# Will this change to a Trainium2 kernel pass its check?

The kernel runs 3 model parts in a row (w2v, aftf, olmo1) on the 8 cores of one Trainium2 chip. It is written with Tile and Bass and kept as a source tree under src/, which a build step joins into one file. The check builds it, runs it in the instruction-level simulator with the race detector on, and compares the outputs with a reference. The source before the change passes.

## The change

~~~diff
--- a/src/schedule.py
+++ b/src/schedule.py
@@ -51,6 +51,7 @@
         project.columns(K, A)
         gather(K, "hA_d", "hA_s")
         attend.steps(K, both, 4)
+        warm.run(K, 24)
         fold = olmo1_fold.Fold(K, 0)
         olmo1_fold.steps(K, fold, 10)
         mlp.run(K, A, range(4), loads=aftf_load.vectors(K) + aftf_load.early(K))
@@ -76,10 +77,10 @@
         near.flip(K)
         olmo1_fold.steps(K, fold)
         warm.run(K, 12)
-        mix.run(K, aftf_load.late(K))
+        mix.run(K, aftf_load.late(K) + olmo1_load.gate_up(K, "up11"))
         scatter(K, "mix2_d", "mix2_s")
         mlp.run(K, B, (0, 1))
-        project.matmuls(K, P, olmo1_load.gate_up(K, "up10", "up11"))
+        project.matmuls(K, P, olmo1_load.gate_up(K, "up10"))
         project.norm(K, P)
         mlp.run(K, B, (2,))
         for p in (C, D):
@@ -97,19 +98,21 @@
         finish.run(K, C, ("stg2", 2))
         stores.send_stripes(K, a["y0_root"], w2v.A.stripes, a["yA"])
         olmo1_enter.run(K, a["y2"])
-        mlp.run(K, B, downs=(5, 6), loads=olmo1_load.down(K, "dn00", "dn01"))
+        mlp.run(K, B, downs=(5, 6))
         olmo1_enter.columns(K)
         z3 = gather(K, "z3_d", "z3_s", later=True)
         mlp.run(K, B, downs=(7,))
         mlp.run(K, D, range(4))
         down.residual(K)
         olmo1_fold.steps(K, fold)
+        warm.run(K, 20)
         z3()
         scatter(K, "pB_d0", "pB_s0")
         scatter(K, "pB_d1", "pB_s1")
     names = ("p2_1_d0", "p2_1_d1", "p3_d0", "p3_d1", "y0_root", "y1_root", "y2_root0", "y2_root1")
     with exchange.round_of(K, 8, *names):
-        for q in range(4):
+        gateup.quarter(K, 0, olmo1_load.down(K, "dn00", "dn01"))
+        for q in range(1, 4):
             gateup.quarter(K, q)
         load_(K, "olmo1_3", olmo1_load.down(K, "dn10", "dn11"))
         stores.store(K, *stores.stripe_moves(K, a["y0_root"], w2v.A.stripes))
@@ -118,21 +121,19 @@
         scatter(K, "p2_1_d1", "p2_1_s1")
         finish.run(K, B)
         stores.send_stripes(K, a["y0_root"], w2v.B.stripes, a["yB"])
-        for c in range(2):
+        for c in range(4):
             down.part(K, c)
-        scatter(K, "p3_d0", "p3_s0")
+            if c % 2:
+                scatter(K, f"p3_d{c // 2}", f"p3_s{c // 2}")
         stores.store(K, *stores.stripe_moves(K, a["y0_root"], w2v.B.stripes))
+        down.total(K, 0)
+        stores.send_rows(K, a["y2_root0"], a["y3"][:, 0:1024])
         finish.run(K, D)
         stores.send_stripes(K, a["y1_root"], ((0, 1), (256, 1)), a["y2"])
-        for c in range(2, 4):
-            down.part(K, c)
-        scatter(K, "p3_d1", "p3_s1")
-        stores.store(K, *((K.outs[1][:, c : c + 512], a["y1_root"][:, c : c + 512]) for c in (0, 512)))
-        for h in range(2):
-            down.total(K, h)
-            stores.send_rows(K, a[f"y2_root{h}"], a["y3"][:, 1024 * h : 1024 * h + 1024])
-    for h in range(2):
-        stores.store(K, (K.outs[2][:, 1024 * h : 1024 * h + 1024], a[f"y2_root{h}"][:, :]))
+        down.total(K, 1)
+        stores.send_rows(K, a["y2_root1"], a["y3"][:, 1024:2048])
+    stores.store(K, (K.outs[2][:, 0:1024], a["y2_root0"][:, :]), *((K.outs[1][:, c : c + 512], a["y1_root"][:, c : c + 512]) for c in (0, 512)))
+    stores.store(K, (K.outs[2][:, 1024:2048], a["y2_root1"][:, :]))
 def gather(K, dst, src, later=False):
     return exchange.gather(K, K.A[dst][:, :, :], K.A[src][:, :, :], later)
 def scatter(K, dst, src, later=False):
~~~

## Review

The change moves the load of up11, dn00 and dn01, reorders the parts of down and adds warm runs. In which order does schedule.py run the sections, loads and exchanges around the changed lines?

~~~text
$ cat -n src/schedule.py | sed -n '1,70p'
1	from src.aftf import enter, mix, near
2	from src.aftf import groups as aftf_groups
3	from src.aftf import load as aftf_load
4	from src.aftf import plan as aftf_plan
5	from src.common import arena, consts, exchange, finish, mlp, project, stores, warm
6	from src.common.context import Kernel
7	from src.olmo1 import down, gateup
8	from src.olmo1 import enter as olmo1_enter
9	from src.olmo1 import fold as olmo1_fold
10	from src.olmo1 import load as olmo1_load
11	from src.olmo1 import plan as olmo1_plan
12	from src.w2v import attend, load, qkv
13	from src.w2v import enter as w2v_enter
14	from src.w2v import config as w2v
15	from src.w2v import plan as w2v_plan
16	from src.w2v.groups import GROUP
17	PLAN = {**consts.PLAN, **w2v_plan.PLAN, **aftf_plan.PLAN, **olmo1_plan.PLAN}
18	def run(tc, ins, outs):
19	    nc = tc.nc
20	    with nc.sbuf_tensor("arena", [128, arena.SIZE // 4], arena.F32) as slab:
21	        K = Kernel(tc, ins, outs, arena.Arena(nc, slab, PLAN))
22	        with tc.manual_schedule():
23	            stages(K)
24	def stages(K):
25	    a, load_ = K.A, K.stream.issue
26	    A, B, (C, D), P = GROUP["A"], GROUP["B"], aftf_groups.STRIPES, aftf_groups.PROJECT
27	    load_(K, "first", load.first(K))
28	    K.read_rank()
29	    load.norm_vectors(K)
30	    consts.make(K)
31	    load_(K, "heads", load.entered(K) + load.heads(K) + aftf_load.positions(K) + load.kept(K))
32	    load.other_vectors(K)
33	    with exchange.round_of(K, 6, "h0_1", "mixA_d", "mixB_d", "hA_d", "pA_d0", "pA_d1"):
34	        load.cast(K, 0, 16)
35	        w2v_enter.run(K)
36	        gather(K, "h0_1", "h0_s")
37	        load.biases(K)
38	        load.cast(K, 16, 39)
39	        near.weigh(K)
40	        qkv.run(K, 0, load.second(K) + olmo1_load.vectors(K) + olmo1_load.gate_up(K, "up00", "up01"))
41	        load.residual(K)
42	        qkv.run(K, 1, olmo1_load.gate_up(K, "gate00"))
43	        load_(K, "olmo1_0", olmo1_load.gate_up(K, "gate01"))
44	        both = attend.Attend(K, (w2v.A, w2v.B))
45	        attend.steps(K, both, 12)
46	        scatter(K, "mixA_d", "mixA_s")
47	        olmo1_load.cast(K)
48	        attend.steps(K, both, 4)
49	        project.matmuls(K, A)
50	        project.norm(K, A)
51	        project.columns(K, A)
52	        gather(K, "hA_d", "hA_s")
53	        attend.steps(K, both, 4)
54	        fold = olmo1_fold.Fold(K, 0)
55	        olmo1_fold.steps(K, fold, 10)
56	        mlp.run(K, A, range(4), loads=aftf_load.vectors(K) + aftf_load.early(K))
57	        mlp.run(K, A, downs=range(4))
58	        scatter(K, "pA_d0", "pA_s0")
59	        mlp.run(K, A, downs=range(4, 8))
60	        pA = scatter(K, "pA_d1", "pA_s1", later=True)
61	        attend.steps(K, both, 5)
62	        olmo1_fold.steps(K, fold, 5)
63	        pA()
64	        scatter(K, "mixB_d", "mixB_s")
65	        aftf_load.cast(K)
66	    with exchange.round_of(K, 5, "x1_d", "hB_d", "mix2_d", "h2_d0", "h2_d1"):
67	        finish.run(K, A, ("stg2", 0))
68	        enter.run(K, a["yA"])
69	        project.matmuls(K, B)
70	        project.columns(K, aftf_groups.ENTER)
~~~

The rest of the changed region lies in the second half. What do lines 71 to 139 of schedule.py hold, in order?

~~~text
$ cat -n src/schedule.py | sed -n '71,139p'
71	        x1 = gather(K, "x1_d", "x1_s", later=True)
72	        project.norm(K, B)
73	        project.columns(K, B)
74	        x1()
75	        gather(K, "hB_d", "hB_s")
76	        near.flip(K)
77	        olmo1_fold.steps(K, fold)
78	        warm.run(K, 12)
79	        mix.run(K, aftf_load.late(K))
80	        scatter(K, "mix2_d", "mix2_s")
81	        mlp.run(K, B, (0, 1))
82	        project.matmuls(K, P, olmo1_load.gate_up(K, "up10", "up11"))
83	        project.norm(K, P)
84	        mlp.run(K, B, (2,))
85	        for p in (C, D):
86	            project.columns(K, p)
87	            gather(K, p.hd, p.h)
88	        mlp.run(K, B, (3,), (0, 1))
89	        fold = olmo1_fold.Fold(K, 1)
90	        olmo1_fold.steps(K, fold, 8)
91	    with exchange.round_of(K, 6, "p2_0_d0", "p2_0_d1", "z3_d", "pB_d0", "pB_d1", "y0_root"):
92	        mlp.run(K, C, range(4), range(4), loads=olmo1_load.gate_up(K, "gate10", "gate11"))
93	        scatter(K, "p2_0_d0", "p2_0_s0")
94	        mlp.run(K, C, downs=range(4, 8))
95	        scatter(K, "p2_0_d1", "p2_0_s1")
96	        mlp.run(K, B, downs=(2, 3, 4), beside=fold, every=2)
97	        finish.run(K, C, ("stg2", 2))
98	        stores.send_stripes(K, a["y0_root"], w2v.A.stripes, a["yA"])
99	        olmo1_enter.run(K, a["y2"])
100	        mlp.run(K, B, downs=(5, 6), loads=olmo1_load.down(K, "dn00", "dn01"))
101	        olmo1_enter.columns(K)
102	        z3 = gather(K, "z3_d", "z3_s", later=True)
103	        mlp.run(K, B, downs=(7,))
104	        mlp.run(K, D, range(4))
105	        down.residual(K)
106	        olmo1_fold.steps(K, fold)
107	        z3()
108	        scatter(K, "pB_d0", "pB_s0")
109	        scatter(K, "pB_d1", "pB_s1")
110	    names = ("p2_1_d0", "p2_1_d1", "p3_d0", "p3_d1", "y0_root", "y1_root", "y2_root0", "y2_root1")
111	    with exchange.round_of(K, 8, *names):
112	        for q in range(4):
113	            gateup.quarter(K, q)
114	        load_(K, "olmo1_3", olmo1_load.down(K, "dn10", "dn11"))
115	        stores.store(K, *stores.stripe_moves(K, a["y0_root"], w2v.A.stripes))
116	        mlp.run(K, D, downs=range(8))
117	        scatter(K, "p2_1_d0", "p2_1_s0")
118	        scatter(K, "p2_1_d1", "p2_1_s1")
119	        finish.run(K, B)
120	        stores.send_stripes(K, a["y0_root"], w2v.B.stripes, a["yB"])
121	        for c in range(2):
122	            down.part(K, c)
123	        scatter(K, "p3_d0", "p3_s0")
124	        stores.store(K, *stores.stripe_moves(K, a["y0_root"], w2v.B.stripes))
125	        finish.run(K, D)
126	        stores.send_stripes(K, a["y1_root"], ((0, 1), (256, 1)), a["y2"])
127	        for c in range(2, 4):
128	            down.part(K, c)
129	        scatter(K, "p3_d1", "p3_s1")
130	        stores.store(K, *((K.outs[1][:, c : c + 512], a["y1_root"][:, c : c + 512]) for c in (0, 512)))
131	        for h in range(2):
132	            down.total(K, h)
133	            stores.send_rows(K, a[f"y2_root{h}"], a["y3"][:, 1024 * h : 1024 * h + 1024])
134	    for h in range(2):
135	        stores.store(K, (K.outs[2][:, 1024 * h : 1024 * h + 1024], a[f"y2_root{h}"][:, :]))
136	def gather(K, dst, src, later=False):
137	    return exchange.gather(K, K.A[dst][:, :, :], K.A[src][:, :, :], later)
138	def scatter(K, dst, src, later=False):
139	    return exchange.scatter(K, K.A[dst][:, :, :], K.A[src][:, :, :], later)
~~~

schedule.py lines 82, 100 and 112 to 135 hold the old order: up11 at line 82, dn00 and dn01 at line 100, the four quarters at lines 112 and 113. Which tiles do down.part, down.total and down.residual read and write?

~~~text
$ cat -n src/olmo1/down.py | sed -n '1,43p'
1	from src.common.section import section
2	def part(K, ch):
3	    nc, a = K.nc, K.A
4	    out = a[f"p3_s{ch // 2}"]
5	    with section(K, f"down_olmo1_{ch}") as s:
6	        for half, (clock, copy) in enumerate(((s.dve, nc.vector.tensor_copy), (s.act, nc.scalar.copy))):
7	            ps = a.bank(2 * half + ch % 2)
8	            for n in range(2):
9	                cols = slice(512 * ch + 128 * (2 * half + n), 512 * ch + 128 * (2 * half + n) + 128)
10	                for j in range(8):
11	                    dn, hid = a[f"dn{j // 4}{j // 2 % 2}"], a[f"hid3_s{j // 2}"]
12	                    step = nc.tensor.matmul(ps[:, 256 * n : 256 * n + 256], lhsT=dn[:, j % 2, cols], rhs=hid[:, j % 2, :], start=j == 0, stop=j == 7)
13	                    s.last(s.pe, dn, hid)
14	            clock.wait(s.pe.tick(step))
15	            c = 128 * (ch % 2) + 64 * half
16	            dst = out[:, :, c : c + 64].rearrange("p s (n t) -> p n s t", n=2)
17	            s.free(clock.tick(copy(dst, ps.rearrange("p (n s t) -> p n s t", n=2, s=8))), out, a.pair[half])
18	def residual(K):
19	    nc, a = K.nc, K.A
20	    ps = a.half(6)[:, 0:256]
21	    with section(K, "residual_olmo1") as s:
22	        for n in range(8):
23	            step = nc.tensor.transpose(ps[:, 32 * n : 32 * n + 32], a["y2"][0:32, 128 * n : 128 * n + 128], a["ident"][0:32, 0:32])
24	        s.act.wait(s.pe.tick(step))
25	        s.act.tick(nc.scalar.copy(a["y1T"][:, :], ps))
26	        s.last(s.pe, a["y2"], a["ident"])
27	        s.last(s.act, a["y1T"], a.pair[3])
28	def total(K, h):
29	    nc, a = K.nc, K.A
30	    parts, res, yT, y, ident = a[f"p3_d{h}"], a["y1T"], a[f"y3T{h}"], a["y3"], a["ident"]
31	    with section(K, f"total_olmo1_{h}") as s:
32	        ps, rows = a.bank(4)[:, 0:256], a.half(6)[0:32, :]
33	        nc.tensor.matmul(ps, lhsT=ident[:, :], rhs=res[:, :], start=True, stop=False)
34	        for r in range(8):
35	            step = nc.tensor.matmul(ps, lhsT=ident[:, :], rhs=parts[:, r, :], start=False, stop=r == 7)
36	        s.dve.wait(s.pe.tick(step))
37	        s.pe.wait(s.dve.tick(nc.vector.tensor_copy(yT[:, :], ps)))
38	        for n in range(8):
39	            step = nc.tensor.transpose(rows[:, 128 * n : 128 * n + 128], yT[:, 32 * n : 32 * n + 32], ident[:, :])
40	        s.dve.wait(s.pe.tick(step))
41	        s.dve.tick(nc.vector.tensor_copy(y[:, 1024 * h : 1024 * h + 1024], rows))
42	        s.last(s.pe, parts, res, ident, yT)
43	        s.last(s.dve, y, a.pair[2], a.pair[3])
~~~

Where in the arena does olmo1/plan.py place up10, up11, gate10, gate11, dn00, dn01 and the p3 tiles?

~~~text
$ cat -n src/olmo1/plan.py | sed -n '1,23p'
1	from src.common.types import BF16, F32
2	KB = 1024
3	AT = {"gate00": 0, "gate01": 8, "up00": 46, "up01": 54, "gate10": 16, "gate11": 54, "up10": 8, "up11": 54}
4	SPAN = {"gate00": (2, 15), "up00": (2, 15), "gate01": (2, 8), "up01": (2, 8), "gate10": (11, 16), "up10": (9, 16), "gate11": (13, 15), "up11": (9, 12)}
5	DOWN = {"dn00": (70, 13), "dn01": (78, 13), "dn10": (165, 16), "dn11": (26, 16)}
6	PLAN = {
7	    **{n: (o * KB, (128, 8, 512), BF16, *SPAN[n]) for n, o in AT.items()},
8	    **{n: (o * KB, (128, 2, 2048), BF16, since, 17) for n, (o, since) in DOWN.items()},
9	    **{f"ft0{i}": ((16 + i) * KB, (128, 512), BF16, 6, 8) for i in range(3)},
10	    **{f"ft1{i}": ((102 + i) * KB, (128, 512), BF16, 9, 15) for i in range(3)},
11	    "z3_s": (67 * KB, (128, 8, 32), BF16, 15, 16),
12	    "z3_d": (135 * KB, (128, 8, 256), BF16, 11, 16),
13	    **{f"hid3_s{q}": ((62 + q) * KB, (128, 2, 256), BF16, 16, 17) for q in range(4)},
14	    "sg0": (193 * KB, (128, 256), F32, 16, 16),
15	    "sg1": (194 * KB, (128, 256), F32, 16, 16),
16	    "y1T": (66 * KB, (128, 256), BF16, 15, 17),
17	    **{f"p3_s{h}": ((102, 114)[h] * KB, (128, 8, 256), BF16, 17, 17) for h in range(2)},
18	    **{f"p3_d{h}": ((127 + 4 * h) * KB, (128, 8, 256), BF16, 16, 17) for h in range(2)},
19	    **{f"y3T{h}": ((67 * KB + 512, 66 * KB + 512)[h], (128, 256), BF16, 17, 17) for h in range(2)},
20	    "y3": (121 * KB, (32, 2048), BF16, 17, 17),
21	    "vec3": (197 * KB + 320, (128, 16), F32, 0, 15),
22	    "vec3_b": (197 * KB + 384, (128, 16), BF16, 0, 5),
23	}
~~~

How does section keep the clocks and the waits between sections?

~~~text
$ cat -n src/common/section.py | sed -n '1,40p'
1	from contextlib import contextmanager
2	ENGINES = ("tensor", "scalar", "vector", "gpsimd")
3	def whole(t):
4	    return t[tuple(slice(None) for _ in t.shape)]
5	class Clock:
6	    def __init__(self, section, engine, sem):
7	        self.section, self.engine, self.sem, self.n, self.seen = section, engine, sem, 0, {}
8	    def tick(self, step):
9	        step.then_inc(self.sem, 1)
10	        self.n += 1
11	        return self, self.n
12	    def wait(self, *marks):
13	        for clock, n in marks:
14	            if clock.section is self.section and self.seen.get(clock, 0) < n:
15	                self.seen[clock] = n
16	                self.engine.wait_ge(clock.sem, n)
17	class Section:
18	    def __init__(self, nc, sems, done):
19	        self.done, self.at_end, self.loads = done, {}, {}
20	        self.sp = Clock(self, nc.sync, None)
21	        self.clocks = [Clock(self, getattr(nc, e), sem) for e, sem in zip(ENGINES, sems)]
22	        self.pe, self.act, self.dve, self.pool = self.clocks
23	    def free(self, mark, *tensors):
24	        self.done.setdefault((mark[0].sem, mark[1]), []).extend(map(whole, tensors))
25	    def last(self, clock, *tensors):
26	        for t in tensors:
27	            self.at_end[clock, t.name] = t
28	    def close(self):
29	        for (clock, _), t in self.at_end.items():
30	            self.free((clock, clock.n), t)
31	        for c in self.clocks:
32	            if c.n:
33	                self.done.setdefault((c.sem, c.n), [])
34	@contextmanager
35	def section(K, name):
36	    done = {}
37	    with K.nc.named_scope(name), K.tc.tile_critical(name=name, done=done):
38	        s = Section(K.nc, K.sems, done)
39	        yield s
40	        s.close()
~~~

How does fold use the tiles gate11 and up11, and does it take them in an order that the earlier load of up11 could disturb?

~~~text
$ cat -n src/olmo1/fold.py | sed -n '1,35p'
1	from src.common.section import section
2	from src.common.types import ALU
3	class Fold:
4	    def __init__(self, K, c):
5	        self.K, self.c, self.i, self.scaled, self.added = K, c, 0, [], []
6	        self.todo = [(w, k) for w in ("up", "gate") for k in range(8)]
7	    def into(self, s, _):
8	        self.s = s
9	    def step(self):
10	        if self.i < len(self.todo):
11	            self.scaled.append(self.scale(*self.todo[self.i]))
12	        if 0 < self.i <= len(self.todo):
13	            self.add(*self.todo[self.i - 1])
14	        self.i += 1
15	    def scale(self, w, k):
16	        s, a, nc = self.s, self.K.A, self.K.nc
17	        high, g, t = a[f"{w}{self.c}1"], a["vec3"], a[f"ft{self.c}{self.i % 3}"]
18	        s.last(s.dve, high, g, t)
19	        s.dve.wait(*self.added[-2:-1])
20	        return s.dve.tick(nc.vector.tensor_scalar(out=t[:, :], in0=high[:, k, :], scalar1=g[:, 8 + k : 9 + k], scalar2=None, op0=ALU.mult))
21	    def add(self, w, k):
22	        s, a, nc = self.s, self.K.A, self.K.nc
23	        low, g, t = a[f"{w}{self.c}0"], a["vec3"], a[f"ft{self.c}{(self.i - 1) % 3}"]
24	        s.dve.wait(self.scaled[self.i - 1])
25	        s.last(s.dve, low, g, t)
26	        self.added.append(s.dve.tick(nc.vector.scalar_tensor_tensor(out=low[:, k, :], in0=low[:, k, :], scalar=g[:, k : k + 1], in1=t[:, :], op0=ALU.mult, op1=ALU.add)))
27	def steps(K, fold, n=None):
28	    left = len(fold.todo) + 1 - fold.i
29	    n = left if n is None else min(n, left)
30	    if not n:
31	        return
32	    with section(K, f"fold{fold.c}{fold.i}") as s:
33	        fold.into(s, None)
34	        for _ in range(n):
35	            fold.step()
~~~

Which PSUM bank does warm.run write, and does it release or wait for that bank?

~~~text
$ cat -n src/common/warm.py | sed -n '1,8p'
1	from src.common.section import section
2	def run(K, n):
3	    with section(K, "warm") as s:
4	        ident = K.A["ident"]
5	        for _ in range(n):
6	            step = K.nc.tensor.matmul(K.A.bank(7)[:, 0:128], lhsT=ident[:, :], rhs=ident[:, :], start=True, stop=True)
7	        s.pe.tick(step)
8	        s.last(s.pe, ident, K.A.pair[3])
~~~

warm.py line 6 writes bank 7 of pair 3. Hazards: A, warm (new line 54) in attend's bank; B, up11 over up01; C, section semaphores; D, part 2, part 3 and total 0 before finish D; E, order of sends and stores. For A, does attend hold pair 3 between its steps?

~~~text
$ cat -n src/w2v/attend.py | sed -n '1,80p'
1	from src.common.section import section
2	from src.common.types import ACTF, ALU, AX
3	from src.w2v.config import BLOCK
4	def units(g, b):
5	    q0, n = g.spans[b]
6	    return [(g, b, e, q0 + 128 * i, 128 * i) for i in range(n // 128) for e in range(2)] + [(g, b, None, q0 + n - 64, n - 64)]
7	def pieces(g, b):
8	    q, end = g.spans[b][0], sum(g.spans[b])
9	    while q < end:
10	        stop = min(end, (q // 256 + 1) * 256)
11	        yield q - g.spans[b][0], q // 256, q % 256 // 32, (stop - q) // 32
12	        q = stop
13	class Attend:
14	    def __init__(self, K, groups):
15	        self.K, self.s, self.i = K, None, 0
16	        self.todo = [u for g in groups for b in range(2) for u in units(g, b)]
17	        self.exps, self.scaled, self.flipped, self.copied, self.mixed = [], [], [], [], []
18	    def into(self, s, flips):
19	        assert len(self.flipped) == len(self.copied) or self.flipped[-1][1] in flips, "transposes wait in a bank that is given up"
20	        self.s, self.flips = s, flips
21	    def ends(self, i):
22	        return 0 <= i < len(self.todo) and (i + 1 == len(self.todo) or self.todo[i + 1][:2] != self.todo[i][:2])
23	    def step(self):
24	        K, s, i, n = self.K, self.s, self.i, len(self.todo)
25	        if 0 <= i - 4 < n:
26	            self.copied.append(copy(K, s, self.todo[i - 4], i - 4, *self.flipped[i - 4]))
27	        if i < n:
28	            self.exps.append(weigh(K, s, self.todo[i], i, self.exps[-2:-1], [m for m, _ in self.flipped[i - 4 : i - 3]]))
29	        if 0 <= i - 3 < n:
30	            n_free = len(self.flips) - 1
31	            bank = self.flips[(i - 3) % len(self.flips)]
32	            self.flipped.append(flip(K, s, i - 3, bank, self.scaled[i - 3], self.copied[-1 - n_free : -n_free or None]))
33	        if 0 <= i - 1 < n:
34	            self.scaled.append(scale(K, s, i - 1, self.exps[i - 1]))
35	        if self.ends(i - 4):
36	            self.mixed.append(mix(K, s, *self.todo[i - 4][:2], self.copied[-2:], self.mixed[-1:]))
37	        self.i += 1
38	def weigh(K, s, unit, i, pair_free, p_free):
39	    nc, a = K.nc, K.A
40	    g, b, e, q0, _ = unit
41	    q, kT, pair, p, att = a["q" + g.name], a["kT"], a.pair[i % 2], a[f"p{i % 4}"], a["att1"]
42	    st = att[:, i, :]
43	    s.pe.wait(*pair_free)
44	    for half in range(2):
45	        c = BLOCK * b + 320 * half
46	        for e1 in (0, 1) if e is None else (e,):
47	            rows = slice(64 * e1, 64 * e1 + 64)
48	            out, cols = (pair[rows, half, 0:320], slice(q0, q0 + 64)) if e is None else (pair[:, half, 0:320], slice(q0, q0 + 128))
49	            step = nc.tensor.matmul(out, lhsT=q[rows, cols], rhs=kT[rows, c : c + 320], start=True, stop=True)
50	    s.dve.wait(s.pe.tick(step))
51	    top = s.dve.tick(nc.vector.tensor_reduce(out=st[:, 0:1], in_=pair[:, :, 0:320], axis=AX.XY, op=ALU.max, negate=True))
52	    s.act.wait(top, *p_free)
53	    out = p[:, :].rearrange("p (h c) -> p h c", h=2)
54	    s.last(s.pe, q, kT)
55	    s.last(s.act, pair, att, p)
56	    return s.act.tick(nc.scalar.activation(out=out, in_=pair[:, :, 0:320], func=ACTF.Exp, bias=st[:, 0:1], scale=1.0, accum_out=st[:, 1:2]))
57	def scale(K, s, i, ready):
58	    nc, p, att = K.nc, K.A[f"p{i % 4}"], K.A["att1"]
59	    st = att[:, i, :]
60	    s.dve.wait(ready)
61	    s.dve.wait(s.dve.tick(nc.vector.reciprocal(st[:, 2:3], st[:, 1:2])))
62	    s.last(s.dve, p, att)
63	    return s.dve.tick(nc.vector.tensor_scalar(out=p[:, :], in0=p[:, :], scalar1=st[:, 2:3], scalar2=None, op0=ALU.mult))
64	def flip(K, s, i, bank, ready, bank_free):
65	    nc, p, ps = K.nc, K.A[f"p{i % 4}"], K.A.half(bank)
66	    s.pe.wait(ready, *bank_free)
67	    for r in range(5):
68	        step = nc.tensor.transpose(ps[:, 128 * r : 128 * r + 128], p[:, 128 * r : 128 * r + 128], K.A["ident"][:, :])
69	    s.last(s.pe, p, K.A["ident"], K.A.pair[bank // 2])
70	    return s.pe.tick(step), bank
71	def copy(K, s, unit, i, ready, bank):
72	    nc, a = K.nc, K.A
73	    _, b, e, _, c = unit
74	    cols = a.half(bank)[:, 0:640].rearrange("p (r t) -> p r t", r=5)
75	    clock, put = (s.dve, nc.vector.tensor_copy) if i % 4 == 3 else (s.act, nc.scalar.copy)
76	    clock.wait(ready)
77	    for e1 in (0, 1) if e is None else (e,):
78	        pT, n = a[f"pT{2 * b + e1}"], 64 if e is None else 128
79	        step = put(pT[:, :, c : c + n], cols[:, :, 64 * e1 : 64 * e1 + 64] if e is None else cols)
80	        s.last(clock, pT, a.pair[bank // 2])
~~~

attend.py lines 25 to 32 copy unit i-4 but transpose unit i-3, so while units remain, one transposed unit can wait in a bank when a section ends (the assert at line 19 allows for it). Which bank does attend.steps name, and is it bank 7 or another bank of pair 3, which warm marks?

~~~text
$ cat -n src/w2v/attend.py | sed -n '80,101p'
80	        s.last(clock, pT, a.pair[bank // 2])
81	    return clock.tick(step)
82	def mix(K, s, g, b, ready, bank_free):
83	    nc, a, n = K.nc, K.A, g.spans[b][1]
84	    out, mixed = a.bank(5)[:, 0:n], a[f"mix{g.name}_s"]
85	    s.pe.wait(*ready, *bank_free)
86	    for r in range(5):
87	        for e in range(2):
88	            rows, pT = slice(64 * e, 64 * e + 64), a[f"pT{2 * b + e}"]
89	            step = nc.tensor.matmul(out[rows, :], lhsT=a["v"][:, 5 * b + r, rows], rhs=pT[:, r, 0:n], start=r == 0, stop=r == 4)
90	            s.last(s.pe, pT, a["v"])
91	    s.dve.wait(s.pe.tick(step))
92	    for c, h, s0, ns in pieces(g, b):
93	        step = nc.vector.tensor_copy(mixed[:, s0 : s0 + ns, 32 * h : 32 * h + 32], out[:, c : c + 32 * ns].rearrange("p (s i) -> p s i", i=32))
94	    s.last(s.dve, mixed, a.pair[2])
95	    return s.dve.tick(step)
96	def steps(K, attend, n):
97	    with section(K, f"attend{attend.i}") as s:
98	        attend.into(s, (4, 6))
99	        for _ in range(n):
100	            attend.step()
101	    assert len(attend.copied) == len(attend.flipped) or attend.flipped[-1][1] == 4, "only bank 4 is kept during a pause"
~~~

attend.steps names banks 4 and 6; after 20 steps the last transposed index is 16, term 16 mod 2 = 0, so bank 4 is kept, in pair 2, while warm writes bank 7. For hazards B and C, what do the docs pages say of the done argument of tile_critical (section.py line 37), of its semaphores across sections, and of the memory its accesses are ordered on?

~~~text
$ grep -rnE 'tile_critical|critical section|done=|`done`' docs
(library or docs, not printed)
~~~

The grep pointed to docs/trainium-docs/programming-models/02-tile.md lines 118 to 160: values under done count from the section's entry. For hazard C, which rule holds for a semaphore shared by sections, and for a listed tile read by a later section?

~~~text
$ cat -n docs/trainium-docs/programming-models/02-tile.md | sed -n '116,166p'
(library or docs, not printed)
~~~

Line 157 answers: for a semaphore listed under done, Tile raises the body's own wait_ge of a constant value by the count at entry, and an increment that the core itself makes in the body is held until the previous section's count is reached; by line 153, code after the section that depends on what the body does with a listed tile is held for that tile's value. That serves hazard C. For hazard B, line 154 says of tensors that alloc_sbuf_tensor_at put on common bytes under different names (handles that the kernel builds itself excepted) that Tile orders their accesses in ordinary code and across the boundary of a section with done. For hazard D, which PSUM banks and tiles does finish.run use, which part 2, part 3 and total 0 now precede?

~~~text
$ cat -n src/common/finish.py | sed -n '1,20p'
1	from src.common.section import section
2	from src.common.types import ALU
3	def run(K, p, stats=None):
4	    nc, a, T = K.nc, K.A, p.T
5	    x, y, rows = a[p.x], a[p.y], slice(p.at, p.at + T)
6	    with section(K, f"finish_{p.y}{p.at}") as s:
7	        for half in range(2):
8	            ps, cols = a.bank(2 * half), slice(512 * half, 512 * half + 512)
9	            pd = a[f"{p.pd}{half}"]
10	            for j in range(4):
11	                for r in range(8):
12	                    mm = nc.tensor.matmul(ps[rows, 128 * j : 128 * j + 128], lhsT=pd[:, r, T * j : T * j + T], rhs=a["ident"][:, :], start=r == 0, stop=r == 7)
13	            s.dve.wait(s.pe.tick(mm))
14	            done = s.dve.tick(nc.vector.tensor_tensor(out=y[rows, cols], in0=x[rows, cols], in1=ps[rows, :], op=ALU.add))
15	            if stats:
16	                s.dve.wait(done)
17	                s.dve.tick(nc.vector.bn_stats(out=a[stats[0]][rows, stats[1], 2 + 6 * half : 8 + 6 * half], in_=y[rows, cols]))
18	                s.last(s.dve, a[stats[0]])
19	            s.last(s.pe, pd, a["ident"])
20	        s.last(s.dve, x, y, a.pair[0], a.pair[1])
~~~

finish.py lines 8, 14 and 20 use banks 0 and 2, y, x and pairs 0 and 1, all listed, while total 0 uses banks 4 and 6. The tracking of sends inside Tile was not read and stays open for hazard E. Does the changed kernel pass the check?

## Verdict

1. The change loads up11 in mix and dn00, dn01 in gateup quarter 0, adds two warm runs, and puts part 2, part 3 and total 0 before finish D.
2. A, warm: attend pauses after 20 steps with index 16 in bank 4 (attend.py 31, 96 to 101). Warm writes bank 7 and lists pair 3, so bank 4 survives.
3. B, up11 at 54 KB: up01 is read in fold 0 steps 0 to 7, inside the section at schedule.py line 55. By line 154 of the page, Tile orders accesses to such aliases (alloc_sbuf_tensor_at, different names, no handle built by the kernel) in ordinary code and across the boundary of a section with done. Fold 1 reads up11 in its 8 steps at line 90, before gate11 loads.
4. C, semaphores: values under done count from section entry, and an increment that the core itself makes in the body on a listed semaphore is held until the previous section's count is reached.
5. D, order: parts and finish D use pairs 0 and 1, total uses pairs 2 and 3, each listed.
6. E, sends: eight transfers remain; total 0 needs p3_d0, scattered earlier. The y1_root store follows its send. Tile's tracking of the sends was not read: open, weighed as small, because y2 stores had that form before.

Forecast: passes.

## The check

~~~text
tile_stack_w2v_aftf_olmo1.py: 37 modules, 1235 lines
Relative error of output 0 in the simulator: 3.564e-03
Relative error of output 1 in the simulator: 4.761e-03
Relative error of output 2 in the simulator: 5.818e-03
1 passed
~~~

## What the pass rests on

The change passed, with errors of 3.564e-03, 4.761e-03 and 5.818e-03. The run does not show why. The new warm run of 24 matmuls stands between attend step 20 and the fold, while attend keeps index 16 transposed in bank 4. Does output 0 leave its tolerance if warm writes bank 4 instead of bank 7?

The bank in warm.py guards the transposed probabilities that attend keeps in bank 4 during its pause. With bank 4 and pair 2 listed, the new warm run at schedule.py line 54 puts the identity over columns 0 to 127 in F32 of that bank, after index 16 was transposed and before its copy in the next attend section. The listed pair 2 still orders the copy behind warm, so no race should be reported; the copy takes identity values as probabilities, and output 0 should go wrong.

~~~diff
--- a/src/common/warm.py
+++ b/src/common/warm.py
@@ -3,7 +3,7 @@
     with section(K, "warm") as s:
         ident = K.A["ident"]
         for _ in range(n):
-            step = K.nc.tensor.matmul(K.A.bank(7)[:, 0:128], lhsT=ident[:, :], rhs=ident[:, :], start=True, stop=True)
+            step = K.nc.tensor.matmul(K.A.bank(4)[:, 0:128], lhsT=ident[:, :], rhs=ident[:, :], start=True, stop=True)
         s.pe.tick(step)
-        s.last(s.pe, ident, K.A.pair[3])
+        s.last(s.pe, ident, K.A.pair[2])
 
~~~

Wrong values are likely: the build and the race detector should accept the kernel, and the relative error of output 0 should exceed its tolerance, while outputs 1 and 2 likely keep their errors.

~~~text
tile_stack_w2v_aftf_olmo1.py: 37 modules, 1235 lines
Relative error of output 0 in the simulator: 3.769e-01
Relative error of output 1 in the simulator: 4.761e-03
Relative error of output 2 in the simulator: 5.818e-03
E   AssertionError: relative error 3.768594e-01 > 2e-2 in output 0
E   assert 0.37685937592870355 < 0.02
1 failed
~~~

## Why

The warm run of 24 matmuls after attend's twentieth step spares attend's data because of its bank: attend.py pauses there with index 16 transposed in bank 4 and not yet copied, while warm.py writes bank 7. With warm moved to bank 4 and pair 2 listed in place of pair 3, the relative error of output 0 rose from 3.564e-03 to 3.769e-01, above 2e-2; outputs 1 and 2 kept their errors, and the output names no race. That patch moved all three warm runs, but schedule.py puts only the run of 24 between two attend sections. The runs do not isolate the moved loads or the new order of parts, totals, sends and stores. In these runs, warm matmuls in bank 7 left the outputs within tolerance, while the same matmuls in bank 4, which attend keeps through its pause, spoiled output 0.

Read before the verdict: src/schedule.py:1-70, src/schedule.py:71-139, src/olmo1/down.py:1-43, src/olmo1/plan.py:1-23, src/common/section.py:1-40, src/olmo1/fold.py:1-35, src/common/warm.py:1-8, src/w2v/attend.py:1-80, src/w2v/attend.py:80-101, docs/trainium-docs/programming-models/02-tile.md:116-166, src/common/finish.py:1-20.
